# Will this change to a Trainium2 kernel pass its check?

The kernel runs 3 model parts in a row (starcoder3, gmlpb, pe) on the 8 cores of one Trainium2 chip. It is written with Tile and Bass and kept as a source tree under src/, which a build step joins into one file. The check builds it, runs it in the instruction-level simulator with the race detector on, and compares the outputs with a reference. The source before the change passes.

## The change

~~~diff
--- a/src/star/order.py
+++ b/src/star/order.py
@@ -79,7 +79,6 @@
     s.sp.wait(s.m["kv_all", 1])
     down.load_bias(s)
     gplan.load_win(s, 0, 1)
-    gplan.load_win(s, 0, 0, (0,))
     qkv.receive_kv(s, 0)
     qkv.rotate(s, 0, None, s.flip_ring)
     qkv.turn_v(s, (0, 1, 2), s.flip_ring)
@@ -88,6 +87,7 @@
         for part in qkv.block(s, 1, j, accs):
             next(units)
         qkv.evacuate(s, 1, j, *part, accs)
+        warm.keep(s, 3, accs.ids[accs.n % 2])
         qkv.rotate(s, 1, j, s.flip_ring)
     qkv.receive_kv(s, 1)
     qkv.rotate(s, 1, None, s.flip_ring)
@@ -117,12 +117,15 @@
     wo = B(0, 1)
     for _ in range(5):
         next(s.attention)
+        warm.keep(s, 2, 1)
     for t in range(5):
         for third, _ in enumerate(out.tile(s, t, wo)):
             next(s.attention, None)
-            if t in (2, 3) and third == 0:
+            if t in (2, 3) and third == 1:
                 norm2.turn(s, t - 2, s.flip_ring)
         norm2.send_stats(s, t)
+        if t == 4:
+            norm2.turn(s, 2, s.flip_ring)
         if t:
             norm2.normalise(s, t - 1)
             down.add_bias(s, t - 1)
@@ -130,12 +133,11 @@
     s.m["attention_over"] = [(s.pe, s.pe.n), (s.dve, s.dve.n), (s.act, s.act.n), (s.pool, s.pool.n), *s.m["mix_read"]]
     ring = B(2, 3, 4)
     s.down_ring = B(5, 6, 7)
-    norm2.turn(s, 2, s.flip_ring)
     for m in range(6):
         _whole(s, up.block(s, 0, m, ring))
-        if m in (1, 4):
-            norm2.turn(s, 3 + m // 3, s.flip_ring)
-        if m == 1:
+        if m in (2, 4):
+            norm2.turn(s, 2 + m // 2, s.flip_ring)
+        if m == 2:
             norm2.normalise(s, 4)
             down.add_bias(s, 4)
     down.send_residual(s)
@@ -150,7 +152,7 @@
     gplan.load_wout(s, 0, 0)
     gplan.load_gains(s, 0)
     gplan.load_wout(s, 0, 1)
-    gplan.load_win(s, 0, 0, (2,))
+    gplan.load_win(s, 0, 0)
     gplan.load_win(s, 1, 1)
     gplan.load_rows(s, [(s.pe, s.pe.n)])
     gplan.load_win(s, 1, 0, (0,))
~~~

## Review

The diff edits src/star/order.py in five hunks: it moves a gplan.load_win call, adds warm.keep calls and shifts norm2.turn calls. This read asks which statements stand before and after each moved call and which banks B(...) hands out.

~~~text
$ cat -n src/star/order.py | sed -n '60,139p'
60	        if k == 16:
61	            s.m["tables"] = rope.tables(s, s.raw_tables, s.m["tables_raw"], 5, 64, True, s.wide, s.turn_ring, (s.cos, s.sin))
62	    out.load(s)
63	    up.load(s)
64	    s.m["rows_gone"] = [(s.dve, s.dve.n), (s.pe, s.pe.n)]
65	    first.gain(s, 1, s.dve)
66	    qkv.send_kv(s, 0, *accs[3], B(3))
67	    s.m["h_free"] = s.exchange.signal("h_free", [s.m["acc", 0, 2]])
68	    s.preload(ACT.Exp)
69	    for j in range(3):
70	        qkv.evacuate(s, 0, j, *accs[j], B(j))
71	        qkv.rotate(s, 0, j, s.turn_ring)
72	    accs = B(0, 1)
73	    s.score_ring, s.flip_ring, s.mix_ring = B(2, 3, 4), B(5, 6), B(7)
74	    qkv.send_kv(s, 1, *next(qkv.block(s, 1, None, accs)), accs)
75	    for part in qkv.block(s, 1, 0, accs):
76	        pass
77	    qkv.evacuate(s, 1, 0, *part, accs)
78	    qkv.rotate(s, 1, 0, s.flip_ring)
79	    s.sp.wait(s.m["kv_all", 1])
80	    down.load_bias(s)
81	    gplan.load_win(s, 0, 1)
82	    gplan.load_win(s, 0, 0, (0,))
83	    qkv.receive_kv(s, 0)
84	    qkv.rotate(s, 0, None, s.flip_ring)
85	    qkv.turn_v(s, (0, 1, 2), s.flip_ring)
86	    units = _units(s)
87	    for j in (1, 2):
88	        for part in qkv.block(s, 1, j, accs):
89	            next(units)
90	        qkv.evacuate(s, 1, j, *part, accs)
91	        qkv.rotate(s, 1, j, s.flip_ring)
92	    qkv.receive_kv(s, 1)
93	    qkv.rotate(s, 1, None, s.flip_ring)
94	    qkv.turn_v(s, (3, 4), s.flip_ring)
95	    s.attention = units
96	def _small_loads(s):
97	    raw = Count(s.tc, "tables_raw")
98	    for t, n in ((s.ga, "g_a"), (s.ba, "b_a")):
99	        raw.add(s.act.e.dma_start(out=t, in_=s.ins[N + n].rearrange("(p k) -> p k", p=128)), 16)
100	    for t, n in zip(s.raw_tables, ("cos", "sin")):
101	        s.m["tables_raw"] = raw.add(s.act.e.dma_start(out=t, in_=s.ins[N + n].rearrange("(p t) w -> p t w", p=128)), 16)
102	def _units(s):
103	    for u in range(18):
104	        if u < 15:
105	            attend.scores(s, u, s.score_ring)
106	            attend.start(s, u, s.score_ring)
107	        if u >= 3 and u % 3 == 2:
108	            attend.product(s, (u - 5) // 3, s.mix_ring)
109	            attend.send(s, (u - 5) // 3)
110	        if 1 <= u < 16:
111	            attend.finish(s, u - 1)
112	        if 2 <= u < 17:
113	            attend.turn(s, u - 2, s.flip_ring)
114	        yield
115	def back(s):
116	    B = s.banks.ring
117	    wo = B(0, 1)
118	    for _ in range(5):
119	        next(s.attention)
120	    for t in range(5):
121	        for third, _ in enumerate(out.tile(s, t, wo)):
122	            next(s.attention, None)
123	            if t in (2, 3) and third == 0:
124	                norm2.turn(s, t - 2, s.flip_ring)
125	        norm2.send_stats(s, t)
126	        if t:
127	            norm2.normalise(s, t - 1)
128	            down.add_bias(s, t - 1)
129	    s.preload(ACT.Gelu_apprx_tanh)
130	    s.m["attention_over"] = [(s.pe, s.pe.n), (s.dve, s.dve.n), (s.act, s.act.n), (s.pool, s.pool.n), *s.m["mix_read"]]
131	    ring = B(2, 3, 4)
132	    s.down_ring = B(5, 6, 7)
133	    norm2.turn(s, 2, s.flip_ring)
134	    for m in range(6):
135	        _whole(s, up.block(s, 0, m, ring))
136	        if m in (1, 4):
137	            norm2.turn(s, 3 + m // 3, s.flip_ring)
138	        if m == 1:
139	            norm2.normalise(s, 4)
~~~

Lines 72-73 give accs banks 0 and 1, score_ring 2 to 4, flip_ring 5 and 6, mix_ring 7; lines 115-139 give wo banks 0 and 1 and the old turn places. The diff adds warm.keep with a bank argument; this search asks where warm.keep is defined and which calls of it exist in the tree.

~~~text
$ grep -rnE 'warm\b|def keep' src
src/pe/order.py:1:from src.common import consts, warm
src/pe/order.py:61:    warm.keep(s, 3, 4)
src/pe/order.py:69:    warm.keep(s, 7, 2)
src/pe/order.py:76:    warm.keep(s, 6, 0)
src/pe/order.py:79:    warm.keep(s, 6, 3)
src/common/warm.py:1:def keep(s, n, bank, columns=512):
src/star/order.py:1:from src.common import consts, fold, rope, vectors, warm
src/star/order.py:28:    warm.keep(s, 8, 1)
src/star/order.py:32:    warm.keep(s, 8, 2)
src/star/order.py:40:    warm.keep(s, 4, 3)
~~~

The search showed the definition in src/common/warm.py line 1 and that src/star/order.py line 1 already imports warm, with existing calls at star lines 28, 32 and 40. This read asks what keep writes to its bank, and whether it takes any wait or records any release there.

~~~text
$ cat -n src/common/warm.py | sed -n '1,30p'
1	def keep(s, n, bank, columns=512):
2	    ring = s.banks.ring(bank)
3	    b, ps = ring.take(s.pe)
4	    s.pe.wait(s.m["ident"], s.m["ones"])
5	    rhs = s.c["ones"].unsqueeze(1).to_broadcast([128, columns // 128, 128])
6	    for _ in range(n):
7	        last = s.pe.e.matmul(ps[:, :columns].rearrange("p (a b) -> p a b", b=128), lhsT=s.c["ident"], rhs=rhs, start=True, stop=True)
8	    ring.give(b, s.pe.mark(last))
~~~

The import at src/star/order.py line 1 means warm.keep resolves. Separately, the diff passes accs.ids[accs.n % 2], where accs comes from B(0, 1), and line 116 sets the B of back to s.banks.ring. This read of src/common/banks.py, if the ring lies there, asks how ids and n are kept and when n advances.

~~~text
$ cat -n src/common/banks.py | sed -n '1,60p'
1	from src.common.kit import BF
2	class Banks:
3	    def __init__(self, arena):
4	        self.ap = [b[:, :] for b in arena.banks]
5	        self.credit = [[] for _ in self.ap]
6	    def ring(self, *ids):
7	        return BankRing(self, ids)
8	class BankRing:
9	    def __init__(self, banks, ids):
10	        self.banks, self.ids, self.n = banks, ids, 0
11	    def take(self, clock):
12	        i = self.ids[self.n % len(self.ids)]
13	        self.n += 1
14	        marks, self.banks.credit[i] = self.banks.credit[i], None
15	        assert marks is not None, "the bank's last reader comes later in the program"
16	        clock.wait(*marks)
17	        return i, self.banks.ap[i]
18	    def give(self, i, *marks):
19	        self.banks.credit[i] = [*(self.banks.credit[i] or []), *marks]
20	def half(bank):
21	    return bank.bitcast(BF)
~~~

In src/common/banks.py lines 11-19, ids and n exist; take asserts that no earlier take still holds the bank and waits on its marks, and give appends marks. In warm.py lines 2-8 keep takes, reads ident and ones, and gives. The diff also merges load_win(s, 0, 0, (0,)) and (2,). The question here is who calls and defines load_win.

~~~text
$ grep -rnE 'load_win|"win|\.win\b|"w_in|attention_over|mix_read' src
src/gmlp/order.py:29:            plan.load_win(s, 1, 0, (2,))
src/gmlp/plan.py:5:    s.win = [region(s, x).take(f"win{b}", [128, 2, 4, 1536]) for b, x in enumerate("EF")]
src/gmlp/plan.py:39:def load_win(s, b, side, ks=range(0, 4, 2), after=()):
src/gmlp/plan.py:40:    w = rows(s.ins[N + f"w_in{b}"])[:, :, 1536 * side : 1536 * side + 1536]
src/gmlp/plan.py:42:        s.m.setdefault(("win", b, side), []).append(s.stream.load(s.win[b][:, side, k : k + 2], w[:, k : k + 2], after))
src/gmlp/enter.py:44:            pe.wait(s.m["ghT"], s.m["win", b, side])
src/gmlp/enter.py:47:                    last = pe.e.matmul(ps[64 * h : 64 * h + 64, :256], lhsT=s.ghT[:, k], rhs=s.win[b][:, side, k, 512 * j + 256 * h : 512 * j + 256 * h + 256], start=False, stop=k == 3)
src/star/down.py:38:        over = (s.m["attention_over"], s.m["part_sent", j - SLOTS] if j > SLOTS else None)
src/star/order.py:81:    gplan.load_win(s, 0, 1)
src/star/order.py:82:    gplan.load_win(s, 0, 0, (0,))
src/star/order.py:130:    s.m["attention_over"] = [(s.pe, s.pe.n), (s.dve, s.dve.n), (s.act, s.act.n), (s.pool, s.pool.n), *s.m["mix_read"]]
src/star/order.py:146:    s.sp.wait(s.m["h2", 4], *s.m["attention_over"], *(s.m["acc", 1, j] for j in range(3)), s.m["vT", 1], s.m["kv_read", 1])
src/star/order.py:153:    gplan.load_win(s, 0, 0, (2,))
src/star/order.py:154:    gplan.load_win(s, 1, 1)
src/star/order.py:156:    gplan.load_win(s, 1, 0, (0,))
src/star/attend.py:13:    s.m["mix_read"] = []
src/star/attend.py:62:    s.m["mix_read"].append(s.exchange.read)
~~~

The search showed load_win at src/gmlp/plan.py line 39 with default ks range(0, 4, 2), which is 0 and 2, so the merged call fetches both halves; gmlp/enter.py line 44 waits on the marks. Line 42 goes through s.stream. This read asks where win0 lies, what orders the stream load and what else the same file places in the region.

~~~text
$ cat -n src/gmlp/plan.py | sed -n '1,60p'
1	from src.common.kit import F32, rows
2	from src.common.plan import region
3	from src.gmlp.config import N
4	def place(s):
5	    s.win = [region(s, x).take(f"win{b}", [128, 2, 4, 1536]) for b, x in enumerate("EF")]
6	    places = [[("C", 6144), ("C", 12288)], [("E", 24576), ("A", 15360)]]
7	    s.wout = [[region(s, *x).take(f"wout{b}_{h}", [128, 6, 512]) for h, x in enumerate(p)] for b, p in enumerate(places)]
8	    d = region(s, "D")
9	    s.wpos_raw = d.take("wpos_raw", [128, 4, 512])
10	    s.gs = [d.take(f"gs{b}", [128, 192]) for b in (0, 1)]
11	    s.bs = [d.take(f"bs{b}", [128, 192]) for b in (0, 1)]
12	    s.rows_a = d.take("rows_a", [128, 1024])
13	    old = region(s, "G", s.xown_byte)
14	    s.posT = [old.take(f"posT{b}", [128, 4, 512]) for b in (0, 1)]
15	    s.gX = d.take("gX", [64, 512])
16	    s.gxn, s.ghT = d.take("gxn", [64, 512]), d.take("ghT", [128, 4, 64])
17	    s.uv = d.take("uv", [128, 1536])
18	    s.sv, s.mixed = d.take("sv", [128, 4, 192]), d.take("mixed", [128, 4, 192])
19	    s.gate, s.gpT = d.take("gate", [64, 8, 192]), d.take("gpT", [128, 12, 64])
20	    s.gsm = d.take("gsm", [128, 48], F32)
21	    d.at_ = max(d.at_, d.first + 20 * 1024)
22	    s.rows_c, s.y1 = d.take("rows_c", [128, 1024]), d.take("y1", [64, 512])
23	    assert d.at_ <= d.first + 24 * 1024
24	    s.bin_rows, s.bout_rows = [s.rows_a, s.rows_c], [s.rows_a[96:97, :512], s.rows_a[96:97, 512:]]
25	def load_wout(s, b, h, after=()):
26	    mark = s.stream.load(s.wout[b][h], rows(s.ins[N + f"w_out{b}"])[:, 6 * h : 6 * h + 6], after)
27	    s.m.setdefault(("wout", b), []).append(mark)
28	def _rows(s, out, b):
29	    return [s.stream.load(out[32 * i : 32 * i + 1, :], b[i * 1024 : (i + 1) * 1024].unsqueeze(0)) for i in range(3)]
30	def load_wpos0(s, after):
31	    s.m["wpos", 0] = s.stream.load(s.wpos_raw, rows(s.ins[N + "w_pos0"]), after)
32	def load_rows(s, after):
33	    s.sp.wait(*after)
34	    s.m["bin", 0] = _rows(s, s.rows_a, s.ins[N + "b_in0"])
35	    s.m["bout"] = [s.stream.load(s.bout_rows[b], s.ins[N + f"b_out{b}"].unsqueeze(0)) for b in (0, 1)]
36	def load_gains(s, b):
37	    for t, n in ((s.gs[b], f"g_s{b}"), (s.bs[b], f"b_s{b}")):
38	        s.m.setdefault("gsbs", []).append(s.stream.load(t, s.ins[N + n].partition_broadcast(128)))
39	def load_win(s, b, side, ks=range(0, 4, 2), after=()):
40	    w = rows(s.ins[N + f"w_in{b}"])[:, :, 1536 * side : 1536 * side + 1536]
41	    for k in ks:
42	        s.m.setdefault(("win", b, side), []).append(s.stream.load(s.win[b][:, side, k : k + 2], w[:, k : k + 2], after))
43	def load_wpos1(s):
44	    s.m["wpos", 1] = s.stream.load(s.wpos_raw, rows(s.ins[N + "w_pos1"]), s.m["pos_turned", 0])
45	def load_bias1(s):
46	    s.m["bin", 1] = _rows(s, s.rows_c, s.ins[N + "b_in1"])
~~~

Lines 81-82 and 146-156 of src/star/order.py hold both the early and late stream loads, and line 146 holds waits on s.sp. This read of the tail of that file asks which statements precede the late load_win and what the loads around it wait for, and what follows the shifted norm2.turn calls.

~~~text
$ cat -n src/star/order.py | sed -n '138,185p'
138	        if m == 1:
139	            norm2.normalise(s, 4)
140	            down.add_bias(s, 4)
141	    down.send_residual(s)
142	    for m in range(6):
143	        _whole(s, up.block(s, 1, m, ring))
144	        if m == 0:
145	            up0_over = [(s.pe, s.pe.n)]
146	    s.sp.wait(s.m["h2", 4], *s.m["attention_over"], *(s.m["acc", 1, j] for j in range(3)), s.m["vT", 1], s.m["kv_read", 1])
147	    down.load(s, 0)
148	    gplan.load_wpos0(s, up0_over)
149	    down.load(s, 1)
150	    gplan.load_wout(s, 0, 0)
151	    gplan.load_gains(s, 0)
152	    gplan.load_wout(s, 0, 1)
153	    gplan.load_win(s, 0, 0, (2,))
154	    gplan.load_win(s, 1, 1)
155	    gplan.load_rows(s, [(s.pe, s.pe.n)])
156	    gplan.load_win(s, 1, 0, (0,))
157	    gplan.load_gains(s, 1)
158	    eplan.load_early(s, [(s.act, s.act.n)])
159	    for m in range(6):
160	        _whole(s, up.block(s, 2, m, ring))
161	        if m == 1:
162	            for t in range(3):
163	                _whole(s, down.partial(s, 0, t, s.down_ring, (s.dve, s.act)[t % 2]))
164	            down.send(s, 0, 0, 3)
165	    up2_over = [(s.pe, s.pe.n)]
166	    s.bulk = _bulk(s)
167	    fill(s, 24)
168	    down.settle(s)
169	    _whole(s, down.partial(s, 0, 3, s.down_ring, s.dve))
170	    down.send(s, 0, 3, 1)
171	    fill(s, 4)
172	    pos.turn(s, 0, B(1, 2))
173	    fill(s, 5)
174	    s.sp.wait(*up2_over, *s.m["got", 0])
175	    down.load(s, 2)
176	    gplan.load_wpos1(s)
177	    gplan.load_bias1(s)
178	    down.own(s, 0, range(4), s.down_ring, s.act)
179	def _whole(s, steps):
180	    for _ in steps:
181	        pass
182	    down.settle(s)
183	def _bulk(s):
184	    for m in range(6):
185	        down.settle(s)
~~~

The diff shifts norm2.turn for tiles 0 to 3 in src/star/order.py; only the turn of tile 2 changes its place relative to norm2.normalise, and it now stands before normalise(s, 3). This read of src/star/norm2.py asks which tile turn reads and writes, which marks it waits for and publishes, and how it uses the flip ring.

~~~text
$ cat -n src/star/norm2.py | sed -n '1,60p'
1	from src.common import norm
2	from src.common.banks import half
3	from src.common.clock import Ring
4	from src.common.kit import F32, ALU
5	from src.common.plan import region
6	from src.common.vectors import col
7	from src.star.config import N, TILES, D
8	def place(s):
9	    t = region(s, "G", 2304, 2304 + 2560)
10	    s.norm_st = t.take("norm_st", [128, TILES, 2], F32)
11	    s.norm_got = [t.take(f"norm_got{i}", [128, 8, 2], F32) for i in range(TILES)]
12	    s.norm_c = [t.take(f"norm_c{i}", [128, 7], F32) for i in range(TILES)]
13	    s.hn = Ring([t.take(f"hn{i}", [128, 384]) for i in range(2)])
14	    s.hown = [s.g.take(f"hown{i}", [128, 3, 128]) for i in range(TILES)]
15	    s.h2 = region(s, "D").take("h2", [128, TILES, 8, 3, 128])
16	def send_stats(s, t):
17	    s.m["stats", t] = s.exchange.gather(f"st{t}", s.norm_got[t], s.norm_st[:, t], "R p t -> S p R t", [s.m["x2", t]])
18	def normalise(s, t):
19	    dve, c = s.dve, s.norm_c[t]
20	    norm.finish1(s, s.norm_got[t], c, D, s.m["stats", t])
21	    slot, hn = s.hn.take(dve)
22	    mark = dve.mark(dve.e.tensor_scalar(hn, s.x2[:, t], c[:, 0:1], c[:, 3:4], ALU.subtract, ALU.mult))
23	    s.m["hn", t] = (slot, hn, mark)
24	def turn(s, t, ring):
25	    pe = s.pe
26	    slot, hn, mark = s.m["hn", t]
27	    b, ps = ring.take(pe)
28	    pe.wait(mark)
29	    for m in range(3):
30	        last = pe.e.transpose(half(ps)[:, m * 128 : (m + 1) * 128], hn[:, m * 128 : (m + 1) * 128], s.c["ident"])
31	    done = pe.mark(last)
32	    s.hn.give(slot, done)
33	    s.dve.wait(done)
34	    for m in range(3):
35	        mark = s.dve.mark(s.dve.e.tensor_scalar(s.hown[t][:, m], half(ps)[:, m * 128 : (m + 1) * 128], col(s, N + "g_m", m), col(s, N + "b_m", m), ALU.mult, ALU.add))
36	    ring.give(b, mark)
37	    s.m["h2", t] = s.exchange.gather(f"h{t}", s.h2[:, t], s.hown[t], "R p h t -> S p R h t", [mark])
38	    s.m["h_read"] = [*s.m.get("h_read", []), s.exchange.read]
~~~

In norm2.py, turn fills h2 in region D on other cores and normalise uses two hn slots. Open hazards: banks 0 and 1 taken before release; ones overwritten; h2 tile 2 sent after stats 2 instead of stats 3; stream rotation. What orders the earlier gather behind the other uses of region D is still open. Which tiles share region D, and where do ones and the stream come from?

~~~text
$ grep -rnE 'region\(s, "D"|"ones"|def (region|gather|load|block|evacuate|add_bias|tile)\(|s\.stream =|class (Stream|Exchange|Ring)|regions?\b.*"D"|"D": |\("D"|h_read|"mixed"|hown\b' src
src/pe/mlp.py:43:    bias = (s.c["ones"][96:97, :48], s.rows_c[96:97, :], s.m["ebd"])
src/pe/plan.py:7:    f, a, c, d, e = region(s, "F"), region(s, "A", 21504), region(s, "C", 6144), region(s, "D"), region(s, "E")
src/pe/plan.py:25:    s.ehown, s.emix = f.take("ehown", [128, T]), f.take("emix", [128, T])
src/pe/plan.py:52:def load(s, names, after):
src/pe/qkv.py:8:def block(s, name, ring):
src/pe/qkv.py:16:def evacuate(s, name, acc, ring, rot_ring):
src/pe/out.py:5:def tile(s, t, ring):
src/pe/out.py:10:    pe.e.matmul(o, lhsT=s.c["ones"][0:1, :], rhs=s.ebo, start=True, stop=False)
src/pe/out.py:37:    mark = s.dve.mark(s.dve.e.tensor_scalar(s.ehown, half(ps)[:, :T], gain, None, ALU.mult))
src/pe/out.py:39:    s.m["eh2"] = s.exchange.gather("eh", s.eh2, s.ehown, "R p t -> S p R t", [mark])
src/schedule.py:53:    shown = {"out1": s.out1[:, :]}
src/schedule.py:55:        shown |= {(name, i): t[:, :] for i, t in enumerate(tensors)}
src/schedule.py:57:    for key, t in shown.items():
src/common/clock.py:27:class Ring:
src/common/norm.py:53:    def evacuate(j, last, dst, src, b):
src/common/norm.py:67:        evacuate(j, pe.e.matmul(ps[:, :n], lhsT=s.c["ones"][:2, :], rhs=rows[:, j], start=True, stop=True), out[:, j], ps[:, :n], b)
src/common/warm.py:4:    s.pe.wait(s.m["ident"], s.m["ones"])
src/common/warm.py:5:    rhs = s.c["ones"].unsqueeze(1).to_broadcast([128, columns // 128, 128])
src/common/stream.py:3:class Stream:
src/common/stream.py:8:    def load(self, out, in_, after=()):
src/common/consts.py:11:    s.c = {n: region.take(n, [128, 128]) for n in ("ident", "ones", "diag", "edge", "rot_half", "rot_pair")}
src/common/consts.py:16:    s.m["ones"] = fill(s, t["ones"], 1.0)
src/common/plan.py:8:    "D": (120, 150),
src/common/plan.py:12:def region(s, span, first=0, last=None):
src/common/vectors.py:12:def load(s):
src/common/exchange.py:5:class Exchange:
src/common/exchange.py:29:    def gather(self, name, out, in_, pattern, after=(), **sizes):
src/common/softmax.py:4:class Rings:
src/build.py:158:def load(name):
src/gmlp/pos.py:12:        clock.wait(done, s.m["residual_sent"], s.m["h_read"], s.m["folded", 0, 0] if b else None)
src/gmlp/gate.py:30:    for lhsT, rhs in ((s.c["ones"][96:97, :P], s.bout_rows[b]), (s.c["ident"][:P, :P], x)):
src/gmlp/plan.py:8:    d = region(s, "D")
src/gmlp/plan.py:18:    s.sv, s.mixed = d.take("sv", [128, 4, 192]), d.take("mixed", [128, 4, 192])
src/gmlp/enter.py:34:        s.pe.e.matmul(ps[64 * h : 64 * h + 64, :256], lhsT=s.c["ones"][r, :P], rhs=s.bin_rows[b][r, at : at + 256], start=True, stop=False)
src/star/down.py:14:    s.got += [region(s, x, at).take(f"got{j}", [128, TILES, 512]) for j, x, at in ((1, "B", 0), (2, "B", 6144), (3, "D", 24576), (4, "B", 12288), (5, "D", 14336))]
src/star/down.py:17:def load(s, j, after=()):
src/star/down.py:21:def add_bias(s, t):
src/star/down.py:53:        marks.append(s.exchange.signal("free", [s.m["residual_sent"], *s.m["h_read"]]))
src/star/first.py:7:    f, b, d = region(s, "F"), region(s, "B"), region(s, "D")
src/star/first.py:12:    s.ln_junk = region(s, "D", 18432).take("ln_junk", [128, D])
(54 lines in all)
~~~

The search pointed to src/star/first.py line 7 and src/star/down.py line 14 as sharing region D with h2 from norm2.py line 15, and to plan.py line 8 giving D 30 KB. Which tiles of src/star lie in D where h2 tile 2 lands, and which lines place, read and free banks in qkv and out?

~~~text
$ grep -rnE 'region\(|[a-z]\.take\(f?"|ring\.(take|give)|accs?\.(take|give)' src/star
src/star/down.py:8:    b = region(s, "B")
src/star/down.py:9:    s.wd = [b.take(f"wd{j}", [128, 6, 512]) for j in range(6)]
src/star/down.py:10:    s.bd = region(s, "E", 24576).take("bd", [128, 384])
src/star/down.py:11:    s.part = [region(s, "C").take("part0", [128, TILES, 512])]
src/star/down.py:12:    s.part += [region(s, "A", 5120 * (j % SLOTS)).take(f"part{j}", [128, TILES, 512]) for j in range(1, 6)]
src/star/down.py:13:    s.got = [region(s, "G", s.xown_byte + 4096).take("got0", [128, TILES, 512])]
src/star/down.py:14:    s.got += [region(s, x, at).take(f"got{j}", [128, TILES, 512]) for j, x, at in ((1, "B", 0), (2, "B", 6144), (3, "D", 24576), (4, "B", 12288), (5, "D", 14336))]
src/star/down.py:15:    s.y0 = region(s, "C").take("y0", [80, D])
src/star/down.py:30:    b, ps = ring.take(pe)
src/star/down.py:42:        ring.give(b, mark)
src/star/down.py:65:    ring.give(b, done)
src/star/first.py:7:    f, b, d = region(s, "F"), region(s, "B"), region(s, "D")
src/star/first.py:8:    s.x = Ring([f.take(f"xin{i}", [128, D]) for i in range(4)])
src/star/first.py:9:    s.wq = b.take("wq", [128, 24, 384])
src/star/first.py:10:    s.wk, s.wv = s.early.take("wk", [128, 24, 32]), s.early.take("wv", [128, 24, 32])
src/star/first.py:11:    s.hT = (d.take("hTa", [128, 24, 384]), d.take("hTb", [128, 24, 256]))
src/star/first.py:12:    s.ln_junk = region(s, "D", 18432).take("ln_junk", [128, D])
src/star/first.py:13:    s.gab = s.early.take("gab", [128, 2, 24], F32)
src/star/first.py:14:    s.ln_small = s.early.take("ln_small", [128, TILES, 44], F32)
src/star/first.py:71:        b, ps = ring.take(s.pe)
src/star/first.py:87:        ring.give(b, s.m["raw", p, piece, c])
src/star/norm2.py:9:    t = region(s, "G", 2304, 2304 + 2560)
src/star/norm2.py:10:    s.norm_st = t.take("norm_st", [128, TILES, 2], F32)
src/star/norm2.py:11:    s.norm_got = [t.take(f"norm_got{i}", [128, 8, 2], F32) for i in range(TILES)]
src/star/norm2.py:12:    s.norm_c = [t.take(f"norm_c{i}", [128, 7], F32) for i in range(TILES)]
src/star/norm2.py:13:    s.hn = Ring([t.take(f"hn{i}", [128, 384]) for i in range(2)])
src/star/norm2.py:14:    s.hown = [s.g.take(f"hown{i}", [128, 3, 128]) for i in range(TILES)]
src/star/norm2.py:15:    s.h2 = region(s, "D").take("h2", [128, TILES, 8, 3, 128])
src/star/norm2.py:27:    b, ps = ring.take(pe)
src/star/norm2.py:36:    ring.give(b, mark)
src/star/up.py:6:    s.wu = region(s, "A").take("wu", [128, 24, 768])
src/star/up.py:7:    q = region(s, "G", s.q_byte)
src/star/up.py:8:    s.hid = q.take("hid", [128, 6, T])
src/star/up.py:15:    b, ps = ring.take(pe)
src/star/up.py:26:        ring.give(b, s.m["hid", c])
src/star/attend.py:7:    f = region(s, "F")
src/star/attend.py:9:    s.pT = Ring([f.take(f"pT{i}", [128, 4, 3, 128]) for i in range(2)])
src/star/attend.py:10:    s.mix = [f.take(f"mix{t}", [128, 3, 128]) for t in range(TILES)]
src/star/attend.py:11:    d = region(s, "D")
src/star/attend.py:12:    s.mixall = [d.take(f"mixall{t}", [128, 8, 3, 128]) for t in range(TILES)]
(64 lines in all)
~~~

Region D: src/star/attend.py line 12 places mixall tiles of 8x3x128 at its start, the shape of each h2 tile in norm2.py line 15, so h2[2] lies over mixall[2]. The qkv and out bank lines were cut off. Where do block, evacuate, tile and up.block take and give banks, and which lines read mixall and h2?

~~~text
$ grep -rnE '\.give\(|\.take\((s\.|pe|dve|act|clock)|"h2"|s\.h2\b|"x2"|mixall|"mix"|def (block|evacuate|send_kv|tile)|yield' src/star
src/star/down.py:22:    s.dve.wait(s.m["bd"], s.m["x2", t], s.m["hn", t][2])
src/star/down.py:25:    s.m["x2s"] = s.exchange.scatter("x2", s.x2s, s.x2, "R (S p) i f -> S (i p) R f", [s.m["x2b", t] for t in range(TILES)])
src/star/down.py:30:    b, ps = ring.take(pe)
src/star/down.py:34:            yield
src/star/down.py:42:        ring.give(b, mark)
src/star/down.py:45:    yield
src/star/down.py:65:    ring.give(b, done)
src/star/first.py:71:        b, ps = ring.take(s.pe)
src/star/first.py:76:    s.x.give(i, s.m["turned", t][-1][3])
src/star/first.py:87:        ring.give(b, s.m["raw", p, piece, c])
src/star/norm2.py:15:    s.h2 = region(s, "D").take("h2", [128, TILES, 8, 3, 128])
src/star/norm2.py:17:    s.m["stats", t] = s.exchange.gather(f"st{t}", s.norm_got[t], s.norm_st[:, t], "R p t -> S p R t", [s.m["x2", t]])
src/star/norm2.py:21:    slot, hn = s.hn.take(dve)
src/star/norm2.py:27:    b, ps = ring.take(pe)
src/star/norm2.py:32:    s.hn.give(slot, done)
src/star/norm2.py:36:    ring.give(b, mark)
src/star/norm2.py:37:    s.m["h2", t] = s.exchange.gather(f"h{t}", s.h2[:, t], s.hown[t], "R p h t -> S p R h t", [mark])
src/star/order.py:44:    accs = [B(j).take(s.pe) for j in range(4)]
src/star/order.py:114:        yield
src/star/order.py:146:    s.sp.wait(s.m["h2", 4], *s.m["attention_over"], *(s.m["acc", 1, j] for j in range(3)), s.m["vT", 1], s.m["kv_read", 1])
src/star/order.py:186:        yield from up.block(s, 3, m, s.down_ring)
src/star/order.py:190:        yield from down.partial(s, j, t, s.down_ring, s.act)
src/star/up.py:11:def block(s, c, m, ring):
src/star/up.py:15:    b, ps = ring.take(pe)
src/star/up.py:16:    pe.wait(*(s.m["h2", t] for t in range(f, f + n)))
src/star/up.py:19:            yield
src/star/up.py:21:        last = pe.e.matmul(ps[:, :w], lhsT=s.wu[:, k, m * 128 : (m + 1) * 128], rhs=s.h2[:, f : f + n, k // 3, k % 3], start=k == 0, stop=k == 23)
src/star/up.py:26:        ring.give(b, s.m["hid", c])
src/star/up.py:28:    yield
src/star/attend.py:12:    s.mixall = [d.take(f"mixall{t}", [128, 8, 3, 128]) for t in range(TILES)]
src/star/attend.py:21:    b, ps = ring.take(pe)
src/star/attend.py:50:    b, ps = ring.take(pe)
src/star/attend.py:55:    s.pT.give(slot, done)
src/star/attend.py:58:    ring.give(b, mark)
src/star/attend.py:59:    s.m["mix", t] = mark
src/star/attend.py:61:    s.m["mixall", t] = s.exchange.gather(f"mix{t}", s.mixall[t], s.mix[t], "R p h t -> S p R h t", [s.m["mix", t], s.m["h_free"]])
src/star/qkv.py:47:def block(s, p, j, ring):
src/star/qkv.py:50:    i, ps = ring.take(pe)
src/star/qkv.py:58:            yield
src/star/qkv.py:60:    yield i, ps
(59 lines in all)
~~~

Those lines showed up.block taking its bank and waiting on h2 at up.py lines 15-16, and qkv.block one bank at line 50; qkv and out gives were cut off and stay open. The merged load_win moves one load, which the earlier listing tied to src/common/stream.py. Does load rotate queues or semaphores, so that the move shifts counts or ordering?

~~~text
$ cat -n src/common/stream.py | sed -n '1,30p'
1	from src.common.clock import Count
2	RING = 10
3	class Stream:
4	    def __init__(self, tc, sp):
5	        self.sp, self.n = sp, 0
6	        self.lanes = [Count(tc, f"lane{i}") for i in range(RING)]
7	        self.last = [None] * RING
8	    def load(self, out, in_, after=()):
9	        lane = self.n % RING
10	        self.sp.wait(self.last[lane], *after)
11	        mark = self.lanes[lane].add(self.sp.e.dma_start(out=out, in_=in_), 16)
12	        self.last[lane] = mark
13	        self.n += 1
14	        return mark
15	    def slices(self, out, in_, step, after=()):
16	        marks, total = [], out.shape[1]
17	        for k in range(0, total, step):
18	            n = min(step, total - k)
19	            marks += [self.load(out[:, k : k + n], in_[:, k : k + n], after)] * n
20	        return marks
~~~

The stream lines answer the last question: the load rotates over ten lanes and waits, on sp, for the previous load of its lane (stream.py lines 9-12), so a shifted lane keeps its count ordered. Still open are the give lines of qkv and the placement of ones.

## Verdict

1. The change delays a quarter of win0 (half of its side 0), adds warm.keep calls and sends h2 tile 2 earlier.
2. Load: plan.py line 39 defaults to k 0 and 2, so both halves are still loaded. The late place stands behind the waits of order.py line 146, and enter.py line 44 waits on the marks. Lanes shift, but stream.py line 10 waits for the lane's previous load.
3. Banks: keep takes and gives through banks.py lines 11-19, so PE waits for the recorded readers. In the loop the bank is the next one that qkv.block (line 50) would take. The give lines of qkv were not read; that they precede keep is likely, so this stays open with small weight. The placement of ones is likewise unread.
4. Weightiest: h2[2] lies over mixall[2] (norm2.py line 15, attend.py line 12). Formerly its gather followed normalise(3) on DVE; now it follows normalise(2), which waits for stats 2 gathered from norm_st[:, 2] of the cores. x2[2] likely comes after out.tile(2) has read mixall[2], so the loss of stats 3 uncovers nothing.
5. hn: two slots; turn 2 gives its slot before normalise(4) takes it, and turn 1 precedes normalise(3).
6. up.block waits for h2 per tile (up.py line 16). Group 0 formerly began with tiles 0 to 2 sent, and they still are; turns 3 and 4 end before group 1. The order of the norm2 gathers is unchanged.
7. The likely outcome is a pass.

Forecast: passes.

## The check

~~~text
tile_stack_starcoder3_gmlpb_pe.py: 40 modules, 1871 lines
Relative error of output 0 in the simulator: 5.228e-03
Relative error of output 1 in the simulator: 7.930e-03
Relative error of output 2 in the simulator: 8.590e-03
1 passed
~~~

## What the pass rests on

The check passed on the changed kernel. The moved turn of tile 2 now follows out.tile(s, 4), so the wait pe.wait(mark) in norm2.py line 28 is a candidate guard of hn. Does src/star/out.py make PE wait on DVE work later than normalise(s, 2), which would order the hn read in another way?

~~~text
$ cat -n src/star/out.py | sed -n '1,50p'
1	from concourse import bass
2	from src.common.kit import ALU, ACT, rows
3	from src.common.plan import region
4	from src.star.config import N, TILES
5	def place(s):
6	    c, g = region(s, "C"), s.g
7	    s.wo = c.take("wo", [128, 24, 384])
8	    s.xown_byte = g.at_ - g.first
9	    s.xown = g.take("xown", [128, TILES, 384])
10	    s.x2 = g.take("x2", [128, TILES, 384])
11	    tail = region(s, "F", 24 * 1024)
12	    s.bo = tail.take("bo", [1, 384])
13	    s.junk = tail.take("junk", [128, 384])
14	def load(s):
15	    pid = s.pid["sp"] = s.nc.sync.partition_id()
16	    st, x = s.stream, s.ins[N + "x"].rearrange("(t p) n -> p t n", p=128)
17	    s.m["xown"] = st.load(s.xown, x[:, :, bass.ds(pid * 384, 384)])
18	    s.m["bo"] = st.load(s.bo, s.ins[N + "b_o"].unsqueeze(0))
19	    s.m["wo"] = st.slices(s.wo, rows(s.ins[N + "w_o"]), 12)
20	def tile(s, t, ring):
21	    pe, dve, act = s.pe, s.dve, s.act
22	    b, ps = ring.take(pe)
23	    pe.wait(s.m["bo"], s.m["ones"])
24	    pe.e.matmul(ps[:, :384], lhsT=s.c["ones"][:1, :], rhs=s.bo, start=True, stop=False)
25	    pe.wait(s.m["mixall", t])
26	    for k in range(24):
27	        pe.wait(s.m["wo"][k])
28	        last = pe.e.matmul(ps[:, :384], lhsT=s.mixall[t][:, k // 3, k % 3], rhs=s.wo[:, k], start=False, stop=k == 23)
29	        if k % 8 == 7 and k < 23:
30	            yield
31	    done = pe.mark(last)
32	    st = s.norm_st[:, t]
33	    dve.wait(done, s.m["xown"])
34	    x2 = dve.mark(dve.e.scalar_tensor_tensor(s.x2[:, t], ps[:, :384], 1.0, s.xown[:, t], ALU.mult, ALU.add, accum_out=st[:, 0:1]))
35	    ring.give(b, x2)
36	    act.wait(x2, s.m.get(("x2", t - 1)))
37	    s.m["x2", t] = act.mark(act.e.activation(s.junk, s.x2[:, t], ACT.Square, accum_out=st[:, 1:2]))
38	    yield
~~~

In norm2.py lines 18-38, normalise takes an hn slot through Ring, and turn gives it back with a PE mark. Both lean on clock.py, which norm2.py line 3 imports. How do wait, mark and Ring.take work there, and does wait drop a mark that an engine has already passed?

~~~text
$ cat -n src/common/clock.py | sed -n '1,75p'
1	class Count:
2	    def __init__(self, tc, name):
3	        self.name, self.sem, self.n = name, tc.alloc_semaphore(name), 0
4	    def add(self, ins, by=1):
5	        ins.then_inc(self.sem, by)
6	        return self.expect(by)
7	    def expect(self, by):
8	        self.n += by
9	        return (self, self.n)
10	class Clock(Count):
11	    def __init__(self, tc, engine, name):
12	        super().__init__(tc, name)
13	        self.e, self.seen = engine, {}
14	    def wait(self, *marks):
15	        for mark in marks:
16	            if mark is None:
17	                continue
18	            if isinstance(mark, list):
19	                self.wait(*mark)
20	                continue
21	            count, n = mark
22	            if self.seen.get(count.name, 0) < n:
23	                self.e.wait_ge(count.sem, n)
24	                self.seen[count.name] = n
25	    def mark(self, ins):
26	        return self.add(ins)
27	class Ring:
28	    def __init__(self, slots):
29	        self.slots, self.credit, self.n = slots, [[] for _ in slots], 0
30	    def take(self, clock):
31	        i, slot, marks = self.open()
32	        clock.wait(*marks)
33	        return i, slot
34	    def open(self):
35	        i = self.n % len(self.slots)
36	        self.n += 1
37	        marks, self.credit[i] = self.credit[i], None
38	        assert marks is not None, "the slot's last readers come later in the program"
39	        return i, self.slots[i], marks
40	    def give(self, i, *marks):
41	        self.credit[i] = [*(self.credit[i] or []), *marks]
~~~

Neither file showed another order: in out.py, tile(s, 4) makes PE wait for the bank's readers, bo, ones, mixall and wo, and clock.py lines 14-24 skip a mark that is None or whose count, or a later one, that engine has already awaited. Does removing norm2.py line 28 for tile 2 alone leave the hn read of the moved turn without an order?

The wait at norm2.py line 28 makes PE hold the transposes of tile 2 until the DVE write of hn at line 22. With turn 2 moved directly behind send_stats(s, 4), the bank wait of that tile reaches only to a DVE write before normalise(s, 2). Without the wait for tile 2, PE can read the hn slot while DVE still waits for stats 2 or writes the slot, so the detector should report a race between the PE read and the DVE write.

~~~diff
--- a/src/star/norm2.py
+++ b/src/star/norm2.py
@@ -25,7 +25,7 @@
     pe = s.pe
     slot, hn, mark = s.m["hn", t]
     b, ps = ring.take(pe)
-    pe.wait(mark)
+    pe.wait(mark if t != 2 else None)
     for m in range(3):
         last = pe.e.transpose(half(ps)[:, m * 128 : (m + 1) * 128], hn[:, m * 128 : (m + 1) * 128], s.c["ident"])
     done = pe.mark(last)
~~~

Data race: the race detector likely stops the run with RaceCondition on an hn slot, between the DVE tensor_scalar write of normalise(s, 2) and the PE transpose read in turn(s, 2).

~~~text
tile_stack_starcoder3_gmlpb_pe.py: 40 modules, 1871 lines
E   concourse.bass_interp.WorkerRaceCondition: Worker process crashed during simulation: 1 (exit code 1), 2 (exit code 1), 3 (exit code 1), 4 (exit code 1), 6 (exit code 1), 7 (exit code 1)
E   Worker 1 raised bass_rust.RaceCondition: Single-core race (core 0)
E   WRITE(timed_kernel/hn0_144) without proper synchronization with prior op READ(timed_kernel/hn0_144) which is PE instruction #620, but this WRITE is only synchronized with PE instructions through #594.
E   Prior Instruction I-16130 :  PE Matmult out=[dt.bfloat16@bank5_set:[[1024, 128], [1, 128]]] in=[dt.bfloat16@timed_kernel/ident_98_set:[[128, 128], [1, 128]], dt.bfloat16@timed_kernel/hn0_144_set:[[384, 128], [1, 128]]] start_tensor_calc=True stop_tensor_calc=True is_transpose=True tile_size=(128, 128) tile_position=(0, 0)  layer=timed_kernel
E   Current Instruction I-16092 : DVE TensorScalarPtr wait:S[dve]>=178 out=[dt.bfloat16@timed_kernel/hn0_144_set:[[384, 128], [1, 384]]] in=[dt.bfloat16@timed_kernel/x2_130_set+768:[[1920, 128], [1, 384]], dt.float32@timed_kernel/norm_c2_141_set:[[7, 128], [1, 1]], dt.float32@timed_kernel/norm_c2_141_set+3:[[7, 128], [1, 1]]] op0=AluOpType.subtract reverse0=False op1=AluOpType.mult reverse1=False apply_transpose=False is_tensor_scalar_addr=False is_scalar_tensor_tensor=False is_tensor_tensor_scan=False negate_second_output=False  update:S[dve]++1 layer=timed_kernel
E   Prior READ AP: PhysicalAccessPattern(ap=[[384, 128], [1, 128]], offset=0, dtype=dt.bfloat16, dynamic_ap_info=None, memref='timed_kernel/hn0_144', memsetref='timed_kernel/hn0_144_set', shape_register=None, bass_ap=None)
E   Current WRITE AP: PhysicalAccessPattern(ap=[[384, 128], [1, 384]], offset=0, dtype=dt.bfloat16, dynamic_ap_info=None, memref='timed_kernel/hn0_144', memsetref='timed_kernel/hn0_144_set', shape_register=None, bass_ap=None)
E   Shadow view of prior READ:969
E   Shadow view of current WRITE:968
E   Prior Instruction Traceback:
E     File "test_sim_stack_starcoder3_gmlpb_pe.py", line 1161, in test_tile_stack_starcoder3_gmlpb_pe
E       _rtest()
E     File "test_sim_stack_starcoder3_gmlpb_pe.py", line 867, in test_tile_stack_starcoder3_gmlpb_pe
E       _ret = tile_stack_starcoder3_gmlpb_pe_kernel(tc, ins, outs)
E     File "src/main.py:16, in tile_stack_starcoder3_gmlpb_pe_kernel
E       schedule__run(tc, {k: whole(v) for k, v in ins.items()}, [whole(o) for o in outs])
E     File "src/schedule.py:22, in schedule__run
E       star_order__back(s)
E     File "src/star/order.py:128, in star_order__back
E       star_norm2__turn(s, 2, s.flip_ring)
E     File "src/star/norm2.py:30, in star_norm2__turn
E       last = pe.e.transpose(common_banks__half(ps)[:, m * 128 : (m + 1) * 128], hn[:, m * 128 : (m + 1) * 128], s.c["ident"])
E   Current Instruction Traceback:
E     File "test_sim_stack_starcoder3_gmlpb_pe.py", line 1161, in test_tile_stack_starcoder3_gmlpb_pe
E       _rtest()
E     File "test_sim_stack_starcoder3_gmlpb_pe.py", line 867, in test_tile_stack_starcoder3_gmlpb_pe
E       _ret = tile_stack_starcoder3_gmlpb_pe_kernel(tc, ins, outs)
E     File "src/main.py:16, in tile_stack_starcoder3_gmlpb_pe_kernel
E       schedule__run(tc, {k: whole(v) for k, v in ins.items()}, [whole(o) for o in outs])
E     File "src/schedule.py:22, in schedule__run
E       star_order__back(s)
E     File "src/star/order.py:130, in star_order__back
E       star_norm2__normalise(s, t - 1)
E     File "src/star/norm2.py:22, in star_norm2__normalise
E       mark = dve.mark(dve.e.tensor_scalar(hn, s.x2[:, t], c[:, 0:1], c[:, 3:4], common_kit__ALU.subtract, common_kit__ALU.mult))
E   caused by RuntimeError: in instruction I-16092: OpDebugInfo(OpDebugInfoData { op_name: None, tensorizer_id: None, filename: Some("tile_stack_starcoder3_gmlpb_pe.py"), lineno: Some(896), bass_funcname: Some("star_norm2__normalise"), kernel_name: Some("test_tile_stack_starcoder3_gmlpb_pe:timed_kernel"), 
E   (The other workers' errors are in this exception's `raised`, and on stderr.)
1 failed
~~~

## Why

In src/star/norm2.py, turn makes PE wait at line 28 for the mark of the DVE write of hn in normalise (line 22). The change puts turn(s, 2) directly behind send_stats(s, 4), ahead of normalise(s, 3), and the wait moves with it; this kernel passed. With the wait removed for tile 2 alone, the run ended in RaceCondition on hn0: the write by normalise for tile 2 was not synchronised with the prior read by the transpose in turn(s, 2). The runs do not isolate the moved load_win, the warm.keep banks, the other shifted turns or the placement of h2[2] over mixall[2].

Before and after the change, turn(s, 2) held with the PE wait on the hn mark; at its new place it raced without that wait.

Read before the verdict: src/star/order.py:60-139, src/common/warm.py:1-30, src/common/banks.py:1-60, src/gmlp/plan.py:1-60, src/star/order.py:138-185, src/star/norm2.py:1-60, src/common/stream.py:1-30.
